# Will this change to a Trainium2 kernel pass its check?

The kernel runs 3 model parts in a row (ditxl, bertb, codegen350) on the 8 cores of one Trainium2 chip. It is written with Tile and Bass and kept as a source tree under src/, which a build step joins into one file. The check builds it, runs it in the instruction-level simulator with the race detector on, and compares the outputs with a reference. The source before the change passes.

## The change

~~~diff
--- a/src/bertb/qkv.py
+++ b/src/bertb/qkv.py
@@ -14,11 +14,12 @@
     k.dve.tensor_copy(t.b_cols[:], ps).then_inc(s.bc_dve, 1)
 def fixed(k):
     t, s, dve = k.t, k.s, k.dve
+    dve.memset(t.d_hid[64:, 4, :], 0.0).then_inc(s.bf_dve, 1)
     dve.wait_ge(s.op1_act, 6)
     for v in (t.b_qT0, t.b_qT1, t.b_kT0, t.b_kT1):
         dve.memset(v[64:128, :], 0.0).then_inc(s.bf_dve, 1)
     dve.memset(t.b_vA[:, :, :, c.E : c.E + 1], 1.0).then_inc(s.bf_dve, 1)
-    dve.wait_ge(s.bf_dve, 4)
+    dve.wait_ge(s.bf_dve, 5)
     for v in (t.b_kT0, t.b_kT1):
         dve.memset(v[c.AUG : c.AUG + 1, :], 1.0).then_inc(s.bf_dve, 1)
 def hand_over(k, p):
@@ -43,9 +44,9 @@
     into = lambda out: out.rearrange("p (i s b) -> p i s b", s=8, i=c.NT)
     ps = [k.bank(b)[:, : c.T] for b in BANKS]
     act.wait_ge(s.bc_dve, 1)
-    act.wait_ge(s.bf_dve, 7)
+    act.wait_ge(s.bf_dve, 8)
     dve.wait_ge(s.bc_dve, 1)
-    dve.wait_ge(s.bf_dve, 7)
+    dve.wait_ge(s.bf_dve, 8)
     act.wait_ge(s.bq_pe, 1)
     dve.wait_ge(s.bq_pe, 2)
     for h in range(2):
--- a/src/codegen350/ff.py
+++ b/src/codegen350/ff.py
@@ -19,19 +19,15 @@
     k.act.wait_ge(s.cf_pe, 1)
     for m in range(4):
         k.act.activation(t.c_hid[:, m, :], ps[:, m, :], ACT.Gelu_apprx_tanh, bias=t.b_cols[:, 62 + m : 63 + m]).then_inc(s.cf_act, 1)
-def share_start(k):
-    t, s, pe = k.t, k.s, k.pe
-    pe.wait_ge(s.cl_dve, 13)
-    for a in range(2):
-        o, at = k.bank(SHARE[a])[: c.B, :], slice(512 * a, 512 * a + 512)
-        pe.matmul(o, t.c_fr[:], t.c_bdn[:, at], start=True, stop=False, skip_group_check=True)
-        for i in range(4):
-            pe.matmul(o[:, 128 * i : 128 * i + 128], t.c_xm[:, (4 * a + i) % c.XC, :], t.ident[:], start=False, stop=False, skip_group_check=True)
+def own(k):
+    t = k.t
+    for arm in k.dve.switch_core_id(n=128):
+        k.dve.tensor_copy(t.c_xo[:], t.c_x[:, arm.logical % 8 % c.XC, :]).then_inc(k.s.cl_dve, 1)
 def share_down(k, a):
     o, at = k.bank(SHARE[a])[: c.B, :], slice(512 * a, 512 * a + 512)
     k.pe.wait_ge(k.s.cf_act, 4)
     for m in range(4):
-        k.pe.matmul(o, k.t.c_hid[:, m, :], k.t.c_wdn[:, m, at], start=False, stop=False, skip_group_check=True)
+        k.pe.matmul(o, k.t.c_hid[:, m, :], k.t.c_wdn[:, m, at], start=m == 0, stop=False, skip_group_check=True)
 def share(k):
     t, s, pe, act, dve = k.t, k.s, k.pe, k.act, k.dve
     pe.wait_ge(s.cs_dve, 10)
@@ -52,9 +48,12 @@
 def finish(k):
     t, s, pe, dve, pool = k.t, k.s, k.pe, k.dve, k.pool
     ps = k.bank(SUM)[: c.B, :128]
+    pe.wait_ge(s.cl_dve, 13)
+    pe.matmul(ps, t.c_xo[:], t.ident[:], start=True, stop=False)
+    pe.matmul(ps, t.ones[0:1, : c.B], t.c_bdn[:], start=False, stop=False)
     pe.wait_ge(s.x_part, exchange.RECV)
     for r in range(8):
-        last = pe.matmul(ps, t.ident[: c.B, : c.B], t.c_pr[:, r, :], start=r == 0, stop=r == 7)
+        last = pe.matmul(ps, t.ident[: c.B, : c.B], t.c_pr[:, r, :], start=False, stop=r == 7)
     last.then_inc(s.cf_pe, 1)
     dve.wait_ge(s.cf_pe, 4)
     dve.tensor_copy(t.c_blk[:], ps).then_inc(s.cf_dve, 1)
--- a/src/codegen350/plan.py
+++ b/src/codegen350/plan.py
@@ -9,7 +9,7 @@
         at,
         ("c_rot", [128, 128], BF, f, z), ("c_rot4", [128, 4, 128], BF, f, z), ("c_swap", [128, 64, 2], BF, f, z), ("c_row", [1, 2, 128], F32, f, z), ("c_cs", [1, 2, 16], BF, f, z),
         ("c_one", [1, 1], F32, f, z), ("c_csc", [128, 2], F32, f, z), ("c_hrow", [1, 2, 128], BF, f, z),
-        ("c_first", [128, 1], F32, f, z), ("c_fr", [1, B], BF, f, z), ("c_bdn", [1, D], BF, f, z),
+        ("c_bdn", [1, 128], BF, f, z),
     )
 def key(at, i, first):
     return run(at, (f"c_k{i}", CACHE, BF, first, "cattn"))
@@ -35,7 +35,7 @@
         ("c_z", [64, 2, B], BF, "cqkv", "cattn"), ("c_sb", [128, 2, B], BF, "cattn", "cattn"), ("c_nm", [B, 2], F32, "cattn", "cattn"),
         ("c_nmax", [B, 2], BF, "cattn", "cattn"), ("c_mrow", [1, 2, B], BF, "cattn", "cattn"), ("c_p", [128, 4, B], BF, f, "cattn"),
         ("c_ps", [128, 2, B], F32, "cattn", "cattn"), ("c_dd", [128, 2, B], F32, "cattn", "cattn"), ("c_u", [64, 2, B], F32, "cattn", "cattn"), ("c_mix", [128, 2, B], BF, "cattn", "cout"),
-        ("c_hid", [128, 4, B], BF, "cattn", "cout"), ("c_xm", x, BF, "cqkv", "cout"), ("c_part", [B, D], BF, "cout", "cout"),
+        ("c_hid", [128, 4, B], BF, "cattn", "cout"), ("c_xo", h, BF, "cqkv", "cout"), ("c_part", [B, D], BF, "cout", "cout"),
         ("c_pr", [B, 8, 128], BF, "cqkv", "cout"), ("c_blk", [B, 128], BF, "cout", "cout"), ("c_y", [B, 8, 128], BF, "cqkv", "cout"),
     )
 
--- a/src/codegen350/qkv.py
+++ b/src/codegen350/qkv.py
@@ -23,9 +23,6 @@
     t, m = k.t, ln(k)
     variance(k, m, 1), scaled(k, m, 1)
     affine(k, m, 1, t.c_hT[:], t.b_cols[:, 46:54], t.b_cols[:, 54:62], [j % c.XC for j in range(c.KC)])
-def own(k):
-    t = k.t
-    k.dve.tensor_scalar(t.c_xm[:], t.c_x[:], t.c_first[:], None, ALU.mult).then_inc(k.s.cl_dve, 1)
 def products(k):
     t, s, pe, dve, act = k.t, k.s, k.pe, k.dve, k.act
     for i, n in enumerate("qkv"):
--- a/src/codegen350/rot.py
+++ b/src/codegen350/rot.py
@@ -1,10 +1,4 @@
 from src.common.kernel import ALU
-def ranks(k):
-    t, s, dve = k.t, k.s, k.dve
-    for arm in dve.switch_core_id(n=128):
-        one = 1.0 if arm.logical % 8 == 0 else 0.0
-        dve.memset(t.c_first[:], one).then_inc(s.cr_dve, 1)
-        dve.memset(t.c_fr[:], one).then_inc(s.cr_dve, 1)
 def masks(k):
     t, s, dve = k.t, k.s, k.dve
     for out, value in (
@@ -15,7 +9,7 @@
 def rows(k):
     t, s, dve = k.t, k.s, k.dve
     dve.wait_ge(s.rows_c, 48)
-    dve.wait_ge(s.cr_dve, 10)
+    dve.wait_ge(s.cr_dve, 8)
     for h in range(2):
         for odd in range(2):
             at = slice(64 * h + odd, 64 * h + 32, 2)
@@ -23,7 +17,7 @@
             dve.tensor_scalar(t.c_row[:, 1, at], t.c_cs[:, 1, :], -1.0 if odd else 1.0, None, ALU.mult).then_inc(s.cr_dve, 1)
 def rotation(k, bank):
     t, s, dve, pe = k.t, k.s, k.dve, k.pe
-    pe.wait_ge(s.cr_dve, 18)
+    pe.wait_ge(s.cr_dve, 16)
     ps = k.bank(bank)[:, 0:2]
     for i in range(2):
         last = pe.matmul(ps[:, i : i + 1], t.c_row[:, i, :], t.c_one[:], start=True, stop=True)
@@ -33,16 +27,16 @@
     dve.tensor_copy(t.c_csc[:], ps).then_inc(s.cr_dve, 1)
     dve.tensor_copy(t.c_swap[:, :, 0], pairs[:, :, 1]).then_inc(s.cr_dve, 1)
     dve.tensor_copy(t.c_swap[:, :, 1], pairs[:, :, 0]).then_inc(s.cr_dve, 1)
-    dve.wait_ge(s.cr_dve, 21)
+    dve.wait_ge(s.cr_dve, 19)
     dve.tensor_scalar(t.c_swap[:], t.c_swap[:], t.c_csc[:, 1:2], None, ALU.mult).then_inc(s.cr_dve, 1)
-    dve.wait_ge(s.cr_dve, 22)
+    dve.wait_ge(s.cr_dve, 20)
     swapped = t.c_swap[:].rearrange("p a two -> p (a two)")
     dve.scalar_tensor_tensor(t.c_rot[:], t.ident[:], t.c_csc[:, 0:1], swapped, ALU.mult, ALU.add).then_inc(s.cr_dve, 1)
-    dve.wait_ge(s.cr_dve, 23)
+    dve.wait_ge(s.cr_dve, 21)
     for i in range(4):
         h, r = i // 2, i % 2
         dve.tensor_copy(t.c_rot4[:, i, 64 * r : 64 * r + 64], t.c_rot[:, 64 * h : 64 * h + 64]).then_inc(s.cr_dve, 1)
 def zeros(k):
     k.dve.memset(k.t.c_p[:], 0.0).then_inc(k.s.cr_dve, 1)
-COLUMNS, ROT = 19, 27
+COLUMNS, ROT = 17, 25
 
--- a/src/common/exchange.py
+++ b/src/common/exchange.py
@@ -2,7 +2,7 @@
 RECV = 16
 SENT = 16
 TO0 = 4
-LAST = {"sent": 3, "sent_m1": 1, "sent_mix": 2, "sent_h2": 3, "sent_h2b": 3, "sent_hand": 2, "sent_bmix": 1, "sent_hc": 1, "sent_ff": 6, "sent_x1": 1, "sent_pair": 1}
+LAST = {"sent": 2, "sent_m1": 1, "sent_m2": 1, "sent_mix": 2, "sent_h2": 3, "sent_h2b": 3, "sent_hand": 2, "sent_bmix": 1, "sent_hc": 1, "sent_ff": 6, "sent_x1": 1, "sent_pair": 1}
 def all_sent(k, engine):
     for name, n in LAST.items():
         engine.wait_ge(getattr(k.s, name), n * SENT)
--- a/src/common/sems.py
+++ b/src/common/sems.py
@@ -1,6 +1,6 @@
 from src.common.stream import NAMES as STREAM
 COMMON = (
-    "su_pool su_fix enda got0 got1 end end2 late_q late_u late_f late_v sent sent_m1 sent_mix sent_h2 sent_h2b sent_hand sent_bmix sent_hc sent_ff sent_x1 sent_pair sent0 own0 sent1 "
+    "su_pool su_fix enda got0 got1 end end2 late_q late_u late_f late_v sent sent_m1 sent_m2 sent_mix sent_h2 sent_h2b sent_hand sent_bmix sent_hc sent_ff sent_x1 sent_pair sent0 own0 sent1 "
     "own1 sent2 own2 at_pe at_max at_row at_exp at_pv at_mix"
 ).split()
 DITXL = (
--- a/src/ditxl/down.py
+++ b/src/ditxl/down.py
@@ -2,6 +2,7 @@
 from src.common.kernel import ALU
 from src.common.stream import landed
 from src.ditxl import config as c
+from src.ditxl.qkv import FIXED
 BANKS = ((0, 4, 5), (2, 3, 1))
 SUM_BANKS = ((6, 7, 6), (3, 6, 7))
 def down(k, u, first, last_chunk):
@@ -10,16 +11,18 @@
         if u == 0:
             landed(k, pe, "d_wdn")
             pe.wait_ge(s.op1_act, 6)
+            pe.wait_ge(s.bf_dve, 1)
+            pe.wait_ge(s.su_fix, FIXED)
         else:
             dve.wait_ge(s.sent_ff, 3 * exchange.SENT)
     for m in range(first, last_chunk):
         if m >= 3:
             pe.wait_ge(s.dn_dve, 9 * u + m - 2)
         ps = k.bank(BANKS[u][m % 3])[:, :384]
-        for j, n in enumerate(c.CHUNKS):
+        for j in range(5):
             if m == 0:
                 pe.wait_ge(s.up_act, 5 * u + j + 1)
-            mm = pe.matmul(ps, t.d_wdn[:n, j, 128 * m : 128 * m + 128], t.d_hid[:n, j, :], start=j == 0, stop=j == 4)
+            mm = pe.matmul(ps, t.d_wdn[:, j, 128 * m : 128 * m + 128], t.d_hid[:, j, :], start=j == 0, stop=j == 4)
         mm.then_inc(s.dn_pe, 1)
         dve.wait_ge(s.dn_pe, 9 * u + m + 1)
         dve.tensor_copy(t.d_part[:, :, m, :], ps.rearrange("p (s l) -> p s l", s=8)).then_inc(s.dn_dve, 1)
--- a/src/ditxl/heads.py
+++ b/src/ditxl/heads.py
@@ -30,5 +30,6 @@
     pe.wait_ge(s.qv_act, 2)
     attn.second_half(
         k, a, {("T0", 0): lambda: mod.second_sums(k, bank), ("T0", 1): lambda: mod.second_rest(k, bank),
-               ("T0", 3): lambda: (columns.second_biases(k), mod.second_rows(k, bank)), ("row1",): lambda: pe.wait_ge(s.md_dve, 9)})
+               ("T0", 3): lambda: (columns.second_biases(k), mod.second_rows(k, bank)), ("row1",): lambda: pe.wait_ge(s.md_dve, 9),
+               **{("T1", 2 + i): lambda i=i: mod.second_sum(k, a.o_banks[0], i) for i in range(4)}})
 
--- a/src/ditxl/mod.py
+++ b/src/ditxl/mod.py
@@ -42,13 +42,15 @@
     dve.wait_ge(s.md_pe, pe_at + 2)
     dve.tensor_copy(out[:], ps[:n, :128]).then_inc(s.md_dve, 1)
     k.pool.wait_ge(s.md_dve, dve_at + 2)
-def total(k, bank, n, every, sem, dve_at):
+def total(k, bank, n, every, sem, dve_at, senders=range(8)):
     t, s, pe = k.t, k.s, k.pe
-    pe.wait_ge(sem, exchange.RECV)
-    pe.wait_ge(s.md_dve, dve_at + 2)
-    for r in range(8):
+    if senders[0] == 0:
+        pe.wait_ge(sem, exchange.RECV)
+        pe.wait_ge(s.md_dve, dve_at + 2)
+    for r in senders:
         last = pe.matmul(k.bank(bank)[:, :n], every[:, r, :], t.ident_f[:n, :n], start=r == 0, stop=r == 7)
-    last.then_inc(s.md_pe, 1)
+    if senders[-1] == 7:
+        last.then_inc(s.md_pe, 1)
 def first(k, bank):
     t, ps = k.t, k.bank(bank)
     sums(k, ps, t.d_wm1, range(c.M1), "d_wm1")
@@ -83,11 +85,13 @@
 def second_rows(k, bank):
     t = k.t
     rows(k, k.bank(bank), c.M2, t.d_m2, t.d_m2r, 4, 7)
-    exchange.gather(k, t.d_m2a[:], t.d_m2r[:], k.s.x_m2, "R b f -> S b R f")
-def second_total(k, bank):
+    exchange.gather(k, t.d_m2a[:], t.d_m2r[:], k.s.x_m2, "R b f -> S b R f", k.s.sent_m2)
+def second_sum(k, bank, i):
+    if i == 0:
+        k.pe.wait_ge(k.s.at_mix, 2)
+    total(k, bank, c.M2, k.t.d_m2a, k.s.x_m2, 7, range(2 * i, 2 * i + 2))
+def second_values(k, bank):
     t, s, dve = k.t, k.s, k.dve
-    k.pe.wait_ge(s.at_mix, 2)
-    total(k, bank, c.M2, t.d_m2a, s.x_m2, 7)
     b = t.d_cols
     dve.wait_ge(s.md_pe, 7)
     dve.wait_ge(s.co_dve, 3)
--- a/src/ditxl/qkv.py
+++ b/src/ditxl/qkv.py
@@ -7,12 +7,12 @@
 def fixed(k):
     t, s, pool = k.t, k.s, k.pool
     todo = [(t.d_vA[:, :, :, c.E : c.E + 1], 1.0)] + [(v[64:128, :], 0.0) for v in (t.d_qT0, t.d_kT0, t.d_qT1, t.d_kT1)]
-    todo += [(v[c.AUG : c.AUG + 1, :], 1.0) for v in (t.d_kT0, t.d_kT1)]
+    todo += [(v[c.AUG : c.AUG + 1, :], 1.0) for v in (t.d_kT0, t.d_kT1)] + [(t.d_wdn[64:, 4, :], 0.0)]
     pool.wait_ge(s.su_pool, 9)
     for i, (out, value) in enumerate(todo):
         pool.wait_ge(s.su_fix, i)
         pool.memset(out, value).then_inc(s.su_fix, 1)
-FIXED = 7
+FIXED = 8
 def tokens(k):
     t, s, pe = k.t, k.s, k.pe
     pe.wait_ge(s.w_q, 16)
--- a/src/main.py
+++ b/src/main.py
@@ -17,6 +17,7 @@
         spec[layer + "_b_up"] = (ALL,)
         spec[layer + "_w_down"] = (ALL, None)
     spec["bertb_w_up"], spec["bertb_b_up"], spec["bertb_w_down"] = (None, "hbm"), ("hbm",), ("hbm", None)
+    spec["codegen350_b_down"] = (ALL,)
     spec["codegen350_w_o"] = (ALL, None)
     spec["codegen350_k_past"] = (None, ALL, None, None)
     spec["codegen350_v_past"] = (None, ALL, None, None)
--- a/src/plan.py
+++ b/src/plan.py
@@ -46,8 +46,8 @@
 LOADED = {"late_f": {"c_wdn", "c_wo"}, "late_v": {"c_v0", "c_v1", "c_v2", "c_v3"}}
 LATE = LOADED["late_f"] | LOADED["late_v"]
 NEW = {"c_nmax", "c_mrow", "c_ps", "c_dd", "c_u", "c_mix", "c_part"}
-SUM = {"c_pr", "c_blk", "c_y", "ident"}
-FIRST = {n for n, *_ in PLAN} - LATE - NEW - SUM | {"ident"}
-SECOND = NEW | LATE | {"c_sb", "c_nm", "c_p", "c_xm", "c_z", "c_v", "c_hid", "c_hrow", "c_fr", "c_bdn", "c_pr", "ones", "ident"}
+SUM = {"c_pr", "c_blk", "c_y", "c_xo", "c_bdn", "ones", "ident"}
+FIRST = {n for n, *_ in PLAN} - LATE - NEW - SUM | {"ident", "ones", "c_xo", "c_bdn"}
+SECOND = NEW | LATE | {"c_sb", "c_nm", "c_p", "c_z", "c_v", "c_hid", "c_hrow", "c_pr", "ones", "ident"}
 SECOND |= {"d_wdn", "d_hid", "d_part", "d_pr1", "d_mod", "d_r", "d_y", "d_out"}
 
--- a/src/schedule.py
+++ b/src/schedule.py
@@ -35,7 +35,7 @@
     heads.run(k)
     oproj.send_mix(k)
     own.own_rows(k, 6)
-    mod.second_total(k, 4)
+    mod.second_values(k, 4)
     own.residual(k, 6)
     oproj.turn(k, 0), oproj.project(k, 0)
     bqkv.columns(k, 7)
@@ -46,6 +46,7 @@
     oproj.project(k, 1, 1)
     k.pe.wait_ge(k.s.op0_act, 5)
     keys.turns(k, 0, (6, 7, 3))
+    warm(k, 1, 5)
     up.up(k, 0, 0, 2)
     oproj.ln2_start(k, 1)
     keys.turned(k, k.pe, 3)
@@ -57,12 +58,10 @@
     down.residual(k, 0)
     down.down(k, 0, 0, 3), down.send(k, 0, 0)
     down.down(k, 0, 3, 6), down.send(k, 0, 1)
-    down.down(k, 0, 6, 7)
+    down.down(k, 0, 6, 9)
     down.total(k, 0, 0), bqkv.hand_over(k, 0)
-    down.down(k, 0, 7, 8)
-    down.total(k, 0, 1), bqkv.hand_over(k, 1)
-    down.down(k, 0, 8, 9), down.send(k, 0, 2)
-    rot.ranks(k), rot.masks(k), rot.rows(k)
+    down.total(k, 0, 1), bqkv.hand_over(k, 1), down.send(k, 0, 2)
+    rot.masks(k), rot.rows(k)
     up.late(k, 0, 1), up.gelu(k, 1, 0, 1)
     k.act.preload_act_table_set("natural_log_exp_and_others")
     rot.rotation(k, 3)
@@ -105,7 +104,6 @@
     down.send(k, 1, 0), down.send(k, 1, 1)
     down.down(k, 1, 6, 7)
     keys.turned(k, k.pe, 8)
-    down.residual(k, 1)
 def codegen350(k):
     cqkv.ln_start(k)
     down.down(k, 1, 7, 8)
@@ -119,7 +117,7 @@
     k.pe.wait_ge(k.s.ro_act, 2)
     cqkv.products(k)
     keys.back(k, 9, 5), keys.back(k, 11, 1)
-    cqkv.own(k)
+    cff.own(k), down.residual(k, 1)
     k.act.preload_act_table(ACT.Gelu_apprx_tanh)
     k.pe.wait_ge(k.s.dn_dve, 17)
     cff.up(k, 0, 2)
@@ -133,7 +131,6 @@
     down.down(k, 1, 8, 9), down.send(k, 1, 2)
     scores.row(k)
     scores.exps(k)
-    cff.share_start(k)
     k.pe.wait_ge(k.s.dn_dve, 18)
     scores.values(k)
     cff.share_down(k, 0), cff.share_down(k, 1)
--- a/src/stream_order.py
+++ b/src/stream_order.py
@@ -7,6 +7,7 @@
     d.first(k)
     d.second(k)
     b.first(k)
+    wait(s.sent_m2, SENT)
     g.keys(k, 2), g.keys(k, 3)
     wait(s.sent_mix, 2 * SENT)
     b.up(k, 0), b.up(k, 1)
@@ -17,14 +18,13 @@
     g.keys(k, 1)
     wait(s.bo_pe, 3)
     g.qkv(k)
+    wait(s.sent_x1, SENT)
     g.values(k, 2)
-    wait(s.sent_x1, SENT)
+    wait(s.sent_pair, SENT)
     g.values(k, 1)
-    wait(s.sent_pair, SENT)
-    g.values(k, 3)
     wait(s.sent_hc, SENT)
     g.ff(k, 0)
-    g.values(k, 0)
+    g.values(k, 3), g.values(k, 0)
     g.ff(k, 1), g.out(k)
     wait(s.late_v, 64)
 
~~~

## Review

The change edits FIRST, SECOND and SUM in src/plan.py. This read asks how tiles are laid out and how these name sets are defined there.

~~~text
$ cat -n src/plan.py | sed -n '1,52p'
1	from concourse import mybir
2	from src.common.arena import BASE, END, run
3	from src.bertb import plan as b
4	from src.codegen350 import plan as c
5	from src.ditxl import plan as d
6	BF, F32 = mybir.dt.bfloat16, mybir.dt.float32
7	f, z = "load", "cout"
8	CONST, at = run(
9	    0,
10	    ("ident", [128, 128], BF, f, z), ("ones", [128, 128], BF, f, z), ("ident_f", [128, 128], F32, f, z), ("eps6", [128, 1], F32, f, z), ("eps5", [128, 1], F32, f, z),
11	)
12	D_COLS, at = d.columns(at)
13	B_COLS, at = b.columns(at)
14	C_CONSTS, EARLY_AT = c.consts(at)
15	EARLY, MIDDLE_AT = d.early(EARLY_AT)
16	D_FF, b_ff_at = d.ff(EARLY_AT)
17	B_FF, c_wup_at = b.ff(b_ff_at)
18	C_WUP, k0_at = c.wup(c_wup_at)
19	K0, k0_end = c.key(k0_at, 0, "oproj")
20	V3, _ = c.values(EARLY_AT, "bqkv", 3)
21	C_RECEIVED, received_end = c.received(EARLY_AT + 9216)
22	MIDDLE, ROWS_AT = d.middle(MIDDLE_AT)
23	ff_at = MIDDLE_AT + 20736
24	K1, v_at = c.key(MIDDLE_AT, 1, "upc")
25	V12, v_end = c.values(v_at, "upc", 1, 2)
26	B_ROWS, over_wo_end = b.rows(v_end)
27	B_OVER_UP, v0_at = b.over_up(ff_at)
28	V0, over_up_end = c.values(v0_at, "bup", 0)
29	ROWS, FIRST_AT = d.rows(ROWS_AT)
30	B_ACTS, acts_end = b.acts(ROWS_AT)
31	C_WO, _ = c.wo(ROWS_AT)
32	B_FIRST, k2_at = b.first(FIRST_AT)
33	D_MOD2, mod2_end = d.second_mod(k2_at - 18432)
34	assert mod2_end == k2_at
35	C_WQKV, at = c.wqkv(FIRST_AT)
36	C_WDN, at = c.wdn(at)
37	C_ACTS, c_acts_end = c.acts(at)
38	K2, k3_at = c.key(k2_at, 2, "load")
39	K3, end = c.key(k3_at, 3, "load")
40	PLAN = CONST + D_COLS + B_COLS + C_CONSTS + EARLY + D_FF + B_FF + C_WDN + C_WUP + V3 + C_RECEIVED + MIDDLE + V12 + B_ROWS + B_OVER_UP + V0
41	PLAN += ROWS + B_ACTS + C_WO + B_FIRST + D_MOD2 + C_WQKV + C_ACTS + K0 + K1 + K2 + K3
42	FREE = END - BASE - end
43	assert received_end <= EARLY_AT + 2 * 6912 and k0_end <= MIDDLE_AT and over_wo_end <= ff_at and over_up_end <= ff_at + 10368
44	assert c_acts_end <= k2_at and acts_end <= FIRST_AT, (c_acts_end - k2_at, acts_end - FIRST_AT)
45	assert FREE >= 0, FREE
46	LOADED = {"late_f": {"c_wdn", "c_wo"}, "late_v": {"c_v0", "c_v1", "c_v2", "c_v3"}}
47	LATE = LOADED["late_f"] | LOADED["late_v"]
48	NEW = {"c_nmax", "c_mrow", "c_ps", "c_dd", "c_u", "c_mix", "c_part"}
49	SUM = {"c_pr", "c_blk", "c_y", "ident"}
50	FIRST = {n for n, *_ in PLAN} - LATE - NEW - SUM | {"ident"}
51	SECOND = NEW | LATE | {"c_sb", "c_nm", "c_p", "c_xm", "c_z", "c_v", "c_hid", "c_hrow", "c_fr", "c_bdn", "c_pr", "ones", "ident"}
52	SECOND |= {"d_wdn", "d_hid", "d_part", "d_pr1", "d_mod", "d_r", "d_y", "d_out"}
~~~

The change places memsets on d_wdn and d_hid, so their memory lifetimes decide much. This read asks in src/ditxl/plan.py where d_wdn, d_hid and d_m2a live and which phases bound them.

~~~text
$ cat -n src/ditxl/plan.py | sed -n '1,54p'
1	from concourse import mybir
2	from src.common.arena import run
3	from src.ditxl.config import D, E, KC, L, M1, M2, NT, ROWS, T
4	BF, F32 = mybir.dt.bfloat16, mybir.dt.float32
5	def columns(at):
6	    col = [128, KC]
7	    return run(
8	        at,
9	        ("d_rows", [ROWS, 128], BF, "load", "ln1"), ("d_cols", [128, ROWS], F32, "ln1", "cattn"), ("d_bm", [128, M2], F32, "ln1", "attn"),
10	        ("d_rows1", [M1, 128], BF, "load", "ln1"), ("d_b1", [128, M1], F32, "ln1", "ln1"), ("d_cond", [2, 128], BF, "load", "ln1"), ("d_cc", [128, 2], F32, "ln1", "ln1"),
11	        ("d_th", [128, 2], F32, "ln1", "ln1"), ("d_half", [128, 2], F32, "ln1", "ln1"), ("d_silu", [128, 2], BF, "ln1", "attn"),
12	        ("d_m1", [128, M1], F32, "ln1", "ln1"), ("d_m1r", [M1, 128], F32, "ln1", "ln1"),
13	        ("d_sh1", col, F32, "ln1", "qkv"), ("d_sc1", col, F32, "ln1", "qkv"),
14	        ("d_m2", [128, M2], F32, "qkv", "attn"), ("d_m2r", [M2, 128], F32, "qkv", "attn"),
15	        ("d_mod", [128, 4, KC], F32, "attn", "cattn"), ("d_mbo", col, F32, "attn", "oproj"), ("d_mbd", col, F32, "attn", "cattn"),
16	        ("d_st", [128, NT, 3, 6], F32, "ln1", "ln1"), ("d_mv", [128, NT, 2], F32, "ln1", "ln1"), ("d_rs", [128, NT], F32, "ln1", "ln1"),
17	        ("d_nmax", [128, 2 * NT], BF, "attn", "attn"), ("d_rec", [128, NT, 1], F32, "attn", "attn"),
18	    )
19	def early(at):
20	    x, at = run(at, ("d_x", [128, NT, D], BF, "load", "ln1"), ("d_xh", [128, 3, D], BF, "ln1", "ln1"))
21	    p, _ = run(x[0][3], ("d_pT", [128, 2, NT, T], BF, "attn", "attn"))
22	    qk, _ = run(x[0][3], ("d_qk", [128, NT, 288], BF, "qkv", "qkv"))
23	    xt, at = run(at, ("d_xT", [128, KC, T], BF, "ln1", "ln1"), ("d_wm1", [128, 128 * M1], BF, "load", "ln1"), ("d_wm1b", [16, 128 * M1], BF, "load", "ln1"))
24	    rest, at = run(
25	        at,
26	        ("d_hT", [128, KC, T], BF, "ln1", "qkv"), ("d_wqkv", [128, 3, KC, 144], BF, "load", "qkv"),
27	        *((f"d_{n}T{h}", [128, T], BF, "load", "attn") for n in "qk" for h in range(2)), ("d_vA", [128, NT, 2, E + 1], BF, "load", "attn"),
28	    )
29	    return x + p + qk + xt + rest, at
30	def second_mod(at):
31	    return run(at, ("d_wm2", [128, 128 * M2], BF, "load", "attn"), ("d_wm2b", [16, 128 * M2], BF, "load", "attn"))
32	def middle(at):
33	    return run(at, ("d_wo", [128, KC, D], BF, "load", "oproj"), ("d_wup", [128, KC, 576], BF, "load", "boproj"), ("d_wdn", [128, 5, D], BF, "load", "cqkv"))
34	def rows(at):
35	    ch, f = [128, 2, KC, L], "oproj"
36	    first, mid = run(
37	        at,
38	        ("d_mix", [128, NT, 144], BF, "attn", "attn"), ("d_mr", [L, 2, 8, 144], BF, "load", f), ("d_xo", [2 * L, D], BF, "load", f),
39	        ("d_xb", ch, F32, "attn", f), ("d_mT", ch, BF, f, f), ("d_rb", ch, BF, f, f), ("d_c", ch, BF, f, f),
40	        ("d_sq", ch, BF, f, f), ("d_rstd", [128, 2, L], F32, f, f), ("d_t", ch, BF, f, f),
41	    )
42	    blocks, _ = run(mid, ("d_m1a", [M1, 8, 128], F32, "load", "ln1"), ("d_m2a", [M2, 8, 128], F32, "load", "attn"))
43	    last, end = run(
44	        mid,
45	        ("d_h2", ch, BF, f, "upn"), ("d_out", [L, 2, D], BF, "upn", "cattn"), ("d_r", ch, F32, f, "cattn"), ("d_y", ch, BF, "dnc", "cattn"),
46	    )
47	    return first + blocks + last, end
48	def ff(at):
49	    every = [128, 8, KC, L]
50	    return run(
51	        at,
52	        ("d_h2a0", every, BF, "oproj", "upn"), ("d_pr0", every, BF, "oproj", "upn"), ("d_h2a1", every, BF, "oproj", "boproj"),
53	        ("d_hid", [128, 5, 384], BF, "upc", "cqkv"), ("d_part", every, BF, "dnc", "cattn"), ("d_pr1", every, BF, "oproj", "cattn"),
54	    )
~~~

Open hazards: hook order against at_mix and bank o_banks[0]; zero rows of d_wdn and d_hid; counts on sent; stream waits; c_bdn loading. This read asks where at_mix is incremented and where hooks fire in src/common/attn.py.

~~~text
$ cat -n src/common/attn.py | sed -n '73,128p'
73	    for x, w in spans(a):
74	        last = pe.matmul(ps[:, x : x + w], a.kT[h][:, 128 * i : 128 * i + 128], a.qT[h][:, x : x + w], start=True, stop=True)
75	    last.then_inc(s.at_pe, 1)
76	def exp(k, a, h, i):
77	    s, act, n = k.s, k.act, a.n
78	    r = n + 2 + 2 * i if h == 0 else 3 * n + 2 + i
79	    act.wait_ge(s.at_pe, a.b["pe"] + seen(a, r))
80	    act.activation(a.pT[:, h, i, :], slot(k, a, r)[:, : 128 * n], ACT.Exp, scale=a.scale).then_inc(s.at_exp, 1)
81	def pv(k, a, h, i):
82	    s, pe, n = k.s, k.pe, a.n
83	    pe.wait_ge(s.at_exp, a.b["exp"] + h * n + i + 1)
84	    w = a.e + 1
85	    o = k.bank(a.o_banks[h])
86	    for j in range(n):
87	        last = pe.matmul(o[:, w * j : w * j + w], a.pT[:, h, i, 128 * j : 128 * j + 128], a.vA[:, i, h, :w], start=i == 0 and j == 0, stop=i == n - 1, skip_group_check=True)
88	    if i == n - 1:
89	        last.then_inc(s.at_pv, 1)
90	def finish(k, a, h):
91	    s, dve, n, w = k.s, k.dve, a.n, a.e + 1
92	    o = k.bank(a.o_banks[h])[:, : n * w].rearrange("p (j w) -> p j w", w=w)
93	    dve.wait_ge(s.at_pv, a.b["pv"] + h + 1)
94	    if h == 1:
95	        dve.wait_ge(s.at_mix, a.b["mix"] + 2)
96	    dve.reciprocal(a.rec[:], o[:, :, a.e : a.e + 1]).then_inc(s.at_mix, 1)
97	    dve.wait_ge(s.at_mix, a.b["mix"] + 2 * h + 1)
98	    dve.tensor_mul(a.mix[:, :, a.e * h : a.e * h + a.e], o[:, :, : a.e], a.rec[:].to_broadcast([128, n, a.e])).then_inc(s.at_mix, 1)
99	def second_half(k, a, hooks):
100	    n = a.n
101	    at = lambda *p: p in hooks and hooks[p]()
102	    row(k, a, 0, 1)
103	    empty_row(k, a, 0, 1, k.act)
104	    for i in range(n):
105	        s_tile(k, a, 1, i)
106	        maximum(k, a, 1, i)
107	        t_tile(k, a, 0, i)
108	        exp(k, a, 0, i)
109	        at("T0", i)
110	        if i:
111	            pv(k, a, 0, i - 1)
112	    at("row1")
113	    row(k, a, 1, 0)
114	    empty_row(k, a, 1, 0, k.dve)
115	    pv(k, a, 0, n - 1)
116	    row(k, a, 1, 1)
117	    empty_row(k, a, 1, 1, k.dve)
118	    at("row")
119	    for i in range(n):
120	        t_tile(k, a, 1, i)
121	        exp(k, a, 1, i)
122	        at("T1", i)
123	        if i:
124	            pv(k, a, 1, i - 1)
125	        else:
126	            finish(k, a, 0)
127	    pv(k, a, 1, n - 1)
128	    finish(k, a, 1)
~~~

The hook hazard also depends on the sums, the gather and the totals themselves. This read asks in src/ditxl/mod.py which banks, counts and waits they use before the change.

~~~text
$ cat -n src/ditxl/mod.py | sed -n '1,80p'
1	from src.common import exchange
2	from src.common.kernel import ACT, ALU, BF
3	from src.common.setup import IDENT
4	from src.common.stream import landed
5	from src.ditxl import config as c
6	def cond(k, bank):
7	    t, s = k.t, k.s
8	    k.pe.wait_ge(s.su_pool, IDENT)
9	    k.pe.wait_ge(s.rows_m, 32)
10	    ps = k.bank(bank, dt=BF)[:, :2]
11	    k.pe.transpose(ps, t.d_cond[:], t.ident[:2, :2]).then_inc(s.md_pe, 1)
12	    k.dve.wait_ge(s.md_pe, 1)
13	    k.dve.tensor_copy(t.d_cc[:], ps).then_inc(s.md_dve, 1)
14	    k.act.wait_ge(s.md_dve, 1)
15	    k.act.activation(t.d_th[:], t.d_cc[:], ACT.Tanh, scale=0.5).then_inc(s.md_act, 1)
16	    k.dve.wait_ge(s.md_dve, 1)
17	    k.dve.tensor_scalar(t.d_half[:], t.d_cc[:], 0.5, None, ALU.mult).then_inc(s.md_dve, 1)
18	def silu(k):
19	    t, s = k.t, k.s
20	    k.dve.wait_ge(s.md_dve, 2)
21	    k.dve.wait_ge(s.md_act, 1)
22	    k.dve.scalar_tensor_tensor(t.d_silu[:], t.d_th[:], 1.0, t.d_half[:], ALU.add, ALU.mult).then_inc(s.md_dve, 1)
23	def sums(k, ps, w, blocks, load):
24	    t, s, pe = k.t, k.s, k.pe
25	    landed(k, pe, load)
26	    pe.wait_ge(s.md_dve, 3)
27	    for b in blocks:
28	        pe.matmul(ps[:, b : b + 1], w[:, 128 * b : 128 * b + 128], t.d_silu[:, 0:1], start=b == 0, stop=False, skip_group_check=True)
29	def rest(k, ps, w, n, load, mine, pe_at):
30	    t, s, pe, dve = k.t, k.s, k.pe, k.dve
31	    landed(k, pe, load)
32	    for b in range(n):
33	        last = pe.matmul(ps[:, b : b + 1], w[:, 128 * b : 128 * b + 128], t.d_silu[:16, 1:2], start=False, stop=True, skip_group_check=True)
34	    last.then_inc(s.md_pe, 1)
35	    dve.wait_ge(s.md_pe, pe_at + 1)
36	    dve.tensor_copy(mine[:], ps[:, :n]).then_inc(s.md_dve, 1)
37	def rows(k, ps, n, mine, out, pe_at, dve_at):
38	    t, s, pe, dve = k.t, k.s, k.pe, k.dve
39	    pe.wait_ge(s.md_dve, dve_at + 1)
40	    pe.wait_ge(s.su_pool, IDENT + 1)
41	    pe.matmul(ps[:n, :128], mine[:], t.ident_f[:], start=True, stop=True).then_inc(s.md_pe, 1)
42	    dve.wait_ge(s.md_pe, pe_at + 2)
43	    dve.tensor_copy(out[:], ps[:n, :128]).then_inc(s.md_dve, 1)
44	    k.pool.wait_ge(s.md_dve, dve_at + 2)
45	def total(k, bank, n, every, sem, dve_at):
46	    t, s, pe = k.t, k.s, k.pe
47	    pe.wait_ge(sem, exchange.RECV)
48	    pe.wait_ge(s.md_dve, dve_at + 2)
49	    for r in range(8):
50	        last = pe.matmul(k.bank(bank)[:, :n], every[:, r, :], t.ident_f[:n, :n], start=r == 0, stop=r == 7)
51	    last.then_inc(s.md_pe, 1)
52	def first(k, bank):
53	    t, ps = k.t, k.bank(bank)
54	    sums(k, ps, t.d_wm1, range(c.M1), "d_wm1")
55	    rest(k, ps, t.d_wm1b, c.M1, "d_wm1b", t.d_m1, 1)
56	    rows(k, ps, c.M1, t.d_m1, t.d_m1r, 1, 3)
57	    exchange.gather(k, t.d_m1a[:], t.d_m1r[:], k.s.x_m1, "R b f -> S b R f", k.s.sent_m1)
58	def first_total(k, bank):
59	    total(k, bank, c.M1, k.t.d_m1a, k.s.x_m1, 3)
60	def first_columns(k, bank):
61	    t, s, dve = k.t, k.s, k.dve
62	    ps = k.bank(bank)
63	    dve.wait_ge(s.md_pe, 4)
64	    dve.wait_ge(s.b1_dve, 1)
65	    dve.tensor_add(t.d_sh1[:], ps[:, 0:9], t.d_b1[:, 0:9]).then_inc(s.md_dve, 1)
66	    dve.tensor_add(t.d_sc1[:], ps[:, 9:18], t.d_b1[:, 9:18]).then_inc(s.md_dve, 1)
67	def apply_first(k):
68	    t, s, dve, act = k.t, k.s, k.dve, k.act
69	    dve.wait_ge(s.md_dve, 7)
70	    dve.wait_ge(s.ln_ev, c.NT)
71	    act.wait_ge(s.md_dve, 7)
72	    act.wait_ge(s.ln_ev, c.NT)
73	    for j in range(c.KC):
74	        sc, sh = t.d_sc1[:, j : j + 1], t.d_sh1[:, j : j + 1]
75	        if j % 3 == 2:
76	            act.activation(t.d_hT[:, j, :], t.d_xT[:, j, :], ACT.Identity, bias=sh, scale=sc).then_inc(s.md_ha, 1)
77	        else:
78	            dve.tensor_scalar(t.d_hT[:, j, :], t.d_xT[:, j, :], sc, sh, ALU.mult, ALU.add).then_inc(s.md_h, 1)
79	def second_sums(k, bank):
80	    sums(k, k.bank(bank), k.t.d_wm2, range(c.M2), "d_wm2")
~~~

The hooks fire in order with at_mix reaching 2 at attn.py line 98 for head 0. This read asks which banks o_banks and slots of the ditxl heads name in src/ditxl/heads.py.

~~~text
$ cat -n src/ditxl/heads.py | sed -n '1,33p'
1	from src.common import attn
2	from src.ditxl import config as c
3	from src.ditxl import columns, mod, qkv
4	def heads(k):
5	    t = k.t
6	    zero = dict(pe=0, max=0, row=0, exp=0, pv=0, mix=0)
7	    return attn.Heads(c.NT, c.E, c.AUG, c.SCALE, (0, 2, 6), (4, 5), (t.d_qT0, t.d_qT1), (t.d_kT0, t.d_kT1), t.d_vA, t.d_pT, t.d_nmax, t.d_rec, t.d_mix, zero)
8	def run(k):
9	    a, s, pe = heads(k), k.s, k.pe
10	    tile = lambda i: (attn.s_tile(k, a, 0, i), attn.maximum(k, a, 0, i))
11	    bank = a.o_banks[1]
12	    qkv.tokens(k)
13	    columns.columns(k, 4)
14	    qkv.turn(k, 0)
15	    qkv.empty_turn(k, k.act, 0, 0), qkv.empty_turn(k, k.dve, 1, 0)
16	    qkv.turn(k, 1)
17	    qkv.empty_turn(k, k.act, 0, 1), qkv.empty_turn(k, k.act, 1, 1)
18	    pe.wait_ge(s.qt_dve, 1)
19	    tile(0)
20	    pe.wait_ge(s.qt_act, 2)
21	    tile(1)
22	    pe.wait_ge(s.qt_act, 3)
23	    tile(2)
24	    pe.wait_ge(s.co_dve, 1)
25	    qkv.v(k, 0)
26	    tile(3), tile(4), tile(5)
27	    qkv.v(k, 1)
28	    attn.row(k, a, 0, 0)
29	    attn.empty_row(k, a, 0, 0, k.act)
30	    pe.wait_ge(s.qv_act, 2)
31	    attn.second_half(
32	        k, a, {("T0", 0): lambda: mod.second_sums(k, bank), ("T0", 1): lambda: mod.second_rest(k, bank),
33	               ("T0", 3): lambda: (columns.second_biases(k), mod.second_rows(k, bank)), ("row1",): lambda: pe.wait_ge(s.md_dve, 9)})
~~~

heads.py line 7 gives o_banks 4 and 5, so second_sum uses bank 4 as second_values does. The split of sent into sent and sent_m2 is open. This read asks in src/common/exchange.py which sends use the default semaphore and what all_sent waits for.

~~~text
$ cat -n src/common/exchange.py | sed -n '1,44p'
1	from concourse.replica_groups import CoreAddress, get_dma_mask_from_physical, logical_to_physical_core_id
2	RECV = 16
3	SENT = 16
4	TO0 = 4
5	LAST = {"sent": 3, "sent_m1": 1, "sent_mix": 2, "sent_h2": 3, "sent_h2b": 3, "sent_hand": 2, "sent_bmix": 1, "sent_hc": 1, "sent_ff": 6, "sent_x1": 1, "sent_pair": 1}
6	def all_sent(k, engine):
7	    for name, n in LAST.items():
8	        engine.wait_ge(getattr(k.s, name), n * SENT)
9	def gather(k, every, mine, sem, pattern, sent=None):
10	    k.pool.remote_dma_broadcast_einops(every, mine, sem, sent or k.s.sent, repeat=pattern)
11	def scatter(k, every, mine, sem, pattern, sent=None):
12	    k.pool.remote_dma_broadcast_einops(every, mine, sem, sent or k.s.sent, rearrange=pattern)
13	def to_pair(k, sends):
14	    for arm in k.pool.switch_core_id(n=128):
15	        there = logical_to_physical_core_id(arm.logical ^ 1)
16	        mask = get_dma_mask_from_physical(logical_to_physical_core_id(arm.logical), there)
17	        assert bin(mask).count("1") == RECV
18	        peer = CoreAddress.from_physical(there)
19	        for dst, src, sem, sent, waits in sends:
20	            for w, n in waits:
21	                k.pool.wait_ge(w, n)
22	            k.pool.remote_dma(dst, src, sem, sent, peer.pnc, peer.rid, mask)
23	def to_rank0(k, dst_of, src, sem, sent, own):
24	    for arm in k.pool.switch_core_id(n=128):
25	        rank = arm.logical % 8
26	        if rank == 0:
27	            k.pool.dma_start(dst_of(0), src).then_inc(own, 16)
28	            continue
29	        here = logical_to_physical_core_id(arm.logical)
30	        there = logical_to_physical_core_id(arm.logical - rank)
31	        mask, engines = get_dma_mask_from_physical(here, there), 0
32	        for bit in range(16):
33	            if mask >> bit & 1 and bin(engines).count("1") < TO0:
34	                engines |= 1 << bit
35	        peer = CoreAddress.from_physical(there)
36	        k.pool.remote_dma(dst_of(rank), src, sem, sent, peer.pnc, peer.rid, engines)
37	def wait_rank0(engine, sems, sends, sent, own):
38	    for arm in engine.switch_core_id(n=128):
39	        if arm.logical % 8:
40	            engine.wait_ge(sent, sends * TO0)
41	            continue
42	        engine.wait_ge(own, 16 * sends)
43	        for sem in sems:
44	            engine.wait_ge(sem, 7 * TO0)
~~~

Default semaphore use in exchange is at lines 10 and 12 of exchange.py. This read asks for banks, waits and sends in src/codegen350/ff.py.

~~~text
$ cat -n src/codegen350/ff.py | sed -n '1,62p'
1	from src.common import exchange
2	from src.common.kernel import ACT
3	from src.codegen350 import config as c
4	from src.codegen350.load import COUNTS
5	HID, SHARE, SUM = 3, (4, 5), 6
6	def up(k, first, last_chunk):
7	    t, s, pe = k.t, k.s, k.pe
8	    ps = k.bank(HID)[:, : 4 * c.B].rearrange("p (m b) -> p m b", m=4)
9	    if first == 0:
10	        pe.wait_ge(s.late_u, COUNTS["late_u"])
11	    for m in range(first, last_chunk):
12	        for j in range(c.KC):
13	            last = pe.matmul(ps[:, m, :], t.c_wup[:, j, 128 * m : 128 * m + 128], t.c_hT[:, j, :], start=j == 0, stop=j == c.KC - 1)
14	    if last_chunk == 4:
15	        last.then_inc(s.cf_pe, 1)
16	def gelu(k):
17	    t, s = k.t, k.s
18	    ps = k.bank(HID)[:, : 4 * c.B].rearrange("p (m b) -> p m b", m=4)
19	    k.act.wait_ge(s.cf_pe, 1)
20	    for m in range(4):
21	        k.act.activation(t.c_hid[:, m, :], ps[:, m, :], ACT.Gelu_apprx_tanh, bias=t.b_cols[:, 62 + m : 63 + m]).then_inc(s.cf_act, 1)
22	def share_start(k):
23	    t, s, pe = k.t, k.s, k.pe
24	    pe.wait_ge(s.cl_dve, 13)
25	    for a in range(2):
26	        o, at = k.bank(SHARE[a])[: c.B, :], slice(512 * a, 512 * a + 512)
27	        pe.matmul(o, t.c_fr[:], t.c_bdn[:, at], start=True, stop=False, skip_group_check=True)
28	        for i in range(4):
29	            pe.matmul(o[:, 128 * i : 128 * i + 128], t.c_xm[:, (4 * a + i) % c.XC, :], t.ident[:], start=False, stop=False, skip_group_check=True)
30	def share_down(k, a):
31	    o, at = k.bank(SHARE[a])[: c.B, :], slice(512 * a, 512 * a + 512)
32	    k.pe.wait_ge(k.s.cf_act, 4)
33	    for m in range(4):
34	        k.pe.matmul(o, k.t.c_hid[:, m, :], k.t.c_wdn[:, m, at], start=False, stop=False, skip_group_check=True)
35	def share(k):
36	    t, s, pe, act, dve = k.t, k.s, k.pe, k.act, k.dve
37	    pe.wait_ge(s.cs_dve, 10)
38	    for a in range(2):
39	        o, at = k.bank(SHARE[a])[: c.B, :], slice(512 * a, 512 * a + 512)
40	        for h in range(2):
41	            last = pe.matmul(o, t.c_mix[:, h, :], t.c_wo[:, h, at], start=False, stop=h == 1, skip_group_check=True)
42	        last.then_inc(s.cf_pe, 1)
43	    act.wait_ge(s.cf_pe, 2)
44	    act.copy(t.c_part[:, :512], k.bank(SHARE[0])[: c.B, :]).then_inc(s.cf_act, 1)
45	    dve.wait_ge(s.cf_pe, 3)
46	    dve.tensor_copy(t.c_part[:, 512:], k.bank(SHARE[1])[: c.B, :]).then_inc(s.cf_dve, 1)
47	def send_share(k):
48	    t, s, pool = k.t, k.s, k.pool
49	    pool.wait_ge(s.cf_act, 5)
50	    pool.wait_ge(s.cf_dve, 1)
51	    exchange.scatter(k, t.c_pr[:], t.c_part[:], s.x_part, "R t (S f) -> S t R f")
52	def finish(k):
53	    t, s, pe, dve, pool = k.t, k.s, k.pe, k.dve, k.pool
54	    ps = k.bank(SUM)[: c.B, :128]
55	    pe.wait_ge(s.x_part, exchange.RECV)
56	    for r in range(8):
57	        last = pe.matmul(ps, t.ident[: c.B, : c.B], t.c_pr[:, r, :], start=r == 0, stop=r == 7)
58	    last.then_inc(s.cf_pe, 1)
59	    dve.wait_ge(s.cf_pe, 4)
60	    dve.tensor_copy(t.c_blk[:], ps).then_inc(s.cf_dve, 1)
61	    pool.wait_ge(s.cf_dve, 2)
62	    exchange.gather(k, t.c_y[:], t.c_blk[:], s.x_out, "R t f -> S t R f")
~~~

ff.py lines 5 and 30 to 62 put SHARE on banks 4, 5 and SUM on bank 6. The zeroed rows, c_bdn and the value of ones are open. This search asks which lines of src/ write or read d_wdn, d_hid, b_down, c_bdn, c_x and the ones tile, and with which partition ranges.

~~~text
$ grep -rnE 'd_wdn|d_hid|"b_down|c_bdn|b_down"|t\.c_x\b|t\.ones|memset|CHUNKS|ones\b' src
src/ditxl/down.py:11:            landed(k, pe, "d_wdn")
src/ditxl/down.py:19:        for j, n in enumerate(c.CHUNKS):
src/ditxl/down.py:22:            mm = pe.matmul(ps, t.d_wdn[:n, j, 128 * m : 128 * m + 128], t.d_hid[:n, j, :], start=j == 0, stop=j == 4)
src/ditxl/config.py:7:CHUNKS = [128, 128, 128, 128, 64]
src/ditxl/plan.py:33:    return run(at, ("d_wo", [128, KC, D], BF, "load", "oproj"), ("d_wup", [128, KC, 576], BF, "load", "boproj"), ("d_wdn", [128, 5, D], BF, "load", "cqkv"))
src/ditxl/plan.py:53:        ("d_hid", [128, 5, 384], BF, "upc", "cqkv"), ("d_part", every, BF, "dnc", "cattn"), ("d_pr1", every, BF, "oproj", "cattn"),
src/ditxl/up.py:13:        n = c.CHUNKS[m]
src/ditxl/up.py:22:    t, s, act, n = k.t, k.s, k.act, c.CHUNKS[m]
src/ditxl/up.py:24:    act.activation(t.d_hid[:n, m, :], k.bank(bank)[:n, :384], ACT.Gelu_apprx_tanh, bias=t.d_cols[:n, c.B_UP + m : c.B_UP + m + 1]).then_inc(s.up_act, 1)
src/ditxl/up.py:26:    t, s, pe, n = k.t, k.s, k.pe, c.CHUNKS[m]
src/ditxl/load.py:28:    whole(c.B_DOWN, g("b_down"), 9)
src/ditxl/load.py:52:    issue(k, "d_wdn", *parts(t.d_wdn[:, :4, :], wdn, 2), (t.d_wdn[:64, 4, :], g("w_down")[512:576, :]))
src/ditxl/qkv.py:14:        pool.memset(out, value).then_inc(s.su_fix, 1)
src/schedule.py:165:        k.dve.memset(t.c_nm[:], 0.0).then_inc(s.enda, 1)
src/schedule.py:173:        k.dve.memset(t.c_nm[:], 0.0).then_inc(s.end, 1)
src/common/norm_t.py:19:        last = k.pe.matmul(ps, k.t.ones[:], m.rb[:, j, :], start=i == 0, stop=i == len(m.sums) - 1)
src/common/norm_t.py:33:        last = k.pe.matmul(ps, k.t.ones[:], m.sq[:, j, :], start=i == 0, stop=i == len(m.sums) - 1)
src/common/setup.py:4:    pool.memset(t.d_cond[:], 0.0).then_inc(s.su_pool, 1)
src/common/setup.py:5:    pool.memset(t.d_rows[:], 0.0).then_inc(s.su_pool, 1)
src/common/setup.py:6:    pool.memset(t.ident[:], 0.0).then_inc(s.su_pool, 1)
src/common/setup.py:11:    pool.memset(t.ones[:], 1.0).then_inc(s.su_pool, 1)
src/common/setup.py:12:    pool.memset(t.eps6[:], 1e-6).then_inc(s.su_pool, 1)
src/common/setup.py:13:    pool.memset(t.eps5[:], 1e-5).then_inc(s.su_pool, 1)
src/common/setup.py:14:    pool.memset(t.b_rows[:], 0.0).then_inc(s.su_pool, 1)
src/plan.py:10:    ("ident", [128, 128], BF, f, z), ("ones", [128, 128], BF, f, z), ("ident_f", [128, 128], F32, f, z), ("eps6", [128, 1], F32, f, z), ("eps5", [128, 1], F32, f, z),
src/plan.py:51:SECOND = NEW | LATE | {"c_sb", "c_nm", "c_p", "c_xm", "c_z", "c_v", "c_hid", "c_hrow", "c_fr", "c_bdn", "c_pr", "ones", "ident"}
src/plan.py:52:SECOND |= {"d_wdn", "d_hid", "d_part", "d_pr1", "d_mod", "d_r", "d_y", "d_out"}
src/bertb/load.py:8:        (c.B_V, "bertb_b_v", 6), (c.B_O, "bertb_b_o", 6), (c.G_A, "bertb_g_a", 6), (c.B_A, "bertb_b_a", 6), (c.B_DOWN, "bertb_b_down", 6),
src/bertb/qkv.py:19:        dve.memset(v[64:128, :], 0.0).then_inc(s.bf_dve, 1)
src/bertb/qkv.py:20:    dve.memset(t.b_vA[:, :, :, c.E : c.E + 1], 1.0).then_inc(s.bf_dve, 1)
src/bertb/qkv.py:23:        dve.memset(v[c.AUG : c.AUG + 1, :], 1.0).then_inc(s.bf_dve, 1)
src/codegen350/ff.py:27:        pe.matmul(o, t.c_fr[:], t.c_bdn[:, at], start=True, stop=False, skip_group_check=True)
src/codegen350/plan.py:12:        ("c_first", [128, 1], F32, f, z), ("c_fr", [1, B], BF, f, z), ("c_bdn", [1, D], BF, f, z),
src/codegen350/scores.py:28:        last = pe.matmul(own[:, h : h + 1], t.c_z[:, h, :], t.ones[:64, 0:1], start=True, stop=True)
src/codegen350/scores.py:50:    pe.matmul(sp, t.ones[:64, :], flat(t.c_z[:]), start=True, stop=False)
src/codegen350/scores.py:51:    pe.matmul(sp, t.ones[0:1, :], flat(t.c_mrow[:]), start=False, stop=True).then_inc(s.cs_pe, 1)
src/codegen350/scores.py:64:        last = pe.matmul(den, t.ones[:], by_head(t.c_p[:])[:, :, r, :], start=r == 0, stop=r == 1)
src/codegen350/load.py:5:    for dst, src in ((t.c_cs[:, 0, :], g("cos")[:, :]), (t.c_cs[:, 1, :], g("sin")[:, :]), (t.c_bdn[:], g("b_down").rearrange("(a d) -> a d", a=1))):
src/codegen350/rot.py:6:        dve.memset(t.c_first[:], one).then_inc(s.cr_dve, 1)
src/codegen350/rot.py:7:        dve.memset(t.c_fr[:], one).then_inc(s.cr_dve, 1)
(45 lines in all)
~~~

The ordering of the c_bdn load and the counts of cr_dve stay open. This search asks for the lines under src/codegen350 naming cr_dve, cl_dve, rows_c, ROT or late_v.

~~~text
$ grep -rnE 'cr_dve|\bROT\b|cl_dve|late_v|rows_c|exchange\.|s\.sent' src/codegen350
src/codegen350/ff.py:24:    pe.wait_ge(s.cl_dve, 13)
src/codegen350/ff.py:51:    exchange.scatter(k, t.c_pr[:], t.c_part[:], s.x_part, "R t (S f) -> S t R f")
src/codegen350/ff.py:55:    pe.wait_ge(s.x_part, exchange.RECV)
src/codegen350/ff.py:62:    exchange.gather(k, t.c_y[:], t.c_blk[:], s.x_out, "R t f -> S t R f")
src/codegen350/load.py:6:        k.pool.dma_start(dst, src).then_inc(k.s.rows_c, 16)
src/codegen350/load.py:12:COUNTS = {"late_q": 48, "late_u": 32, "late_f": 16 * (2 + 2), "late_v": 64}
src/codegen350/load.py:22:    late(k, k.s.late_v, [piece(k, "v_past", i, (k.t.c_v0, k.t.c_v1, k.t.c_v2, k.t.c_v3)[i])])
src/codegen350/rot.py:6:        dve.memset(t.c_first[:], one).then_inc(s.cr_dve, 1)
src/codegen350/rot.py:7:        dve.memset(t.c_fr[:], one).then_inc(s.cr_dve, 1)
src/codegen350/rot.py:14:        dve.memset(out, value).then_inc(s.cr_dve, 1)
src/codegen350/rot.py:17:    dve.wait_ge(s.rows_c, 48)
src/codegen350/rot.py:18:    dve.wait_ge(s.cr_dve, 10)
src/codegen350/rot.py:22:            dve.tensor_copy(t.c_row[:, 0, at], t.c_cs[:, 0, :]).then_inc(s.cr_dve, 1)
src/codegen350/rot.py:23:            dve.tensor_scalar(t.c_row[:, 1, at], t.c_cs[:, 1, :], -1.0 if odd else 1.0, None, ALU.mult).then_inc(s.cr_dve, 1)
src/codegen350/rot.py:26:    pe.wait_ge(s.cr_dve, 18)
src/codegen350/rot.py:33:    dve.tensor_copy(t.c_csc[:], ps).then_inc(s.cr_dve, 1)
src/codegen350/rot.py:34:    dve.tensor_copy(t.c_swap[:, :, 0], pairs[:, :, 1]).then_inc(s.cr_dve, 1)
src/codegen350/rot.py:35:    dve.tensor_copy(t.c_swap[:, :, 1], pairs[:, :, 0]).then_inc(s.cr_dve, 1)
src/codegen350/rot.py:36:    dve.wait_ge(s.cr_dve, 21)
src/codegen350/rot.py:37:    dve.tensor_scalar(t.c_swap[:], t.c_swap[:], t.c_csc[:, 1:2], None, ALU.mult).then_inc(s.cr_dve, 1)
src/codegen350/rot.py:38:    dve.wait_ge(s.cr_dve, 22)
src/codegen350/rot.py:40:    dve.scalar_tensor_tensor(t.c_rot[:], t.ident[:], t.c_csc[:, 0:1], swapped, ALU.mult, ALU.add).then_inc(s.cr_dve, 1)
src/codegen350/rot.py:41:    dve.wait_ge(s.cr_dve, 23)
src/codegen350/rot.py:44:        dve.tensor_copy(t.c_rot4[:, i, 64 * r : 64 * r + 64], t.c_rot[:, 64 * h : 64 * h + 64]).then_inc(s.cr_dve, 1)
src/codegen350/rot.py:46:    k.dve.memset(k.t.c_p[:], 0.0).then_inc(k.s.cr_dve, 1)
src/codegen350/rot.py:47:COLUMNS, ROT = 19, 27
src/codegen350/qkv.py:10:    exchange.gather(k, k.t.c_ya[:], k.t.b_y[:], k.s.x_hand_c, "R p k l -> S p R k l", k.s.sent_hc)
src/codegen350/qkv.py:14:    return Norm(t.c_x[:], t.c_x[:], t.c_c[:], t.c_sq[:], t.c_rstd[:], t.c_t[:], t.eps5[:], c.D, STATS, (s.cl_pe, s.cl_dve, s.cl_act), base, c.SUMS)
src/codegen350/qkv.py:17:    k.dve.wait_ge(s.x_hand_c, exchange.RECV)
src/codegen350/qkv.py:19:        k.dve.tensor_copy(t.c_x[:, :, 48 * i : 48 * i + 48], t.c_ya[:, 6 + i, :, :]).then_inc(s.cl_dve, 1)
src/codegen350/qkv.py:20:    k.pe.wait_ge(s.cl_dve, 2)
src/codegen350/qkv.py:28:    k.dve.tensor_scalar(t.c_xm[:], t.c_x[:], t.c_first[:], None, ALU.mult).then_inc(k.s.cl_dve, 1)
src/codegen350/qkv.py:37:                pe.wait_ge(s.cl_dve, 5 + j)
~~~

load.py gives rows_c three loads. The memset of d_hid needs the readers of d_xT, which shares its bytes, to be finished, and FIXED is imported from src/ditxl/qkv.py. This read asks what that file imports and which waits tokens and empty_turn hold.

~~~text
$ cat -n src/ditxl/qkv.py | sed -n '1,66p'
1	from src.common.kernel import ACT, ALU
2	from src.common.stream import landed
3	from src.ditxl import config as c
4	TILE_BANK = (6, 7, 0, 1, 2, 3)
5	V_BANK = (4, 5)
6	TURN_BANK = ((6, 0), (2, 6))
7	def fixed(k):
8	    t, s, pool = k.t, k.s, k.pool
9	    todo = [(t.d_vA[:, :, :, c.E : c.E + 1], 1.0)] + [(v[64:128, :], 0.0) for v in (t.d_qT0, t.d_kT0, t.d_qT1, t.d_kT1)]
10	    todo += [(v[c.AUG : c.AUG + 1, :], 1.0) for v in (t.d_kT0, t.d_kT1)]
11	    pool.wait_ge(s.su_pool, 9)
12	    for i, (out, value) in enumerate(todo):
13	        pool.wait_ge(s.su_fix, i)
14	        pool.memset(out, value).then_inc(s.su_fix, 1)
15	FIXED = 7
16	def tokens(k):
17	    t, s, pe = k.t, k.s, k.pe
18	    pe.wait_ge(s.w_q, 16)
19	    landed(k, pe, "d_wk")
20	    for j in range(c.KC):
21	        pe.wait_ge((s.md_h, s.md_h, s.md_ha)[j % 3], (2 * (j // 3) + 1, 2 * (j // 3) + 2, j // 3 + 1)[j % 3])
22	        for n in range(c.NT):
23	            last = pe.matmul(k.bank(TILE_BANK[n])[:, :288], t.d_hT[:, j, 128 * n : 128 * n + 128], t.d_wqkv[:, 0:2, j, :], start=j == 0, stop=j == c.KC - 1)
24	            if j == c.KC - 1:
25	                last.then_inc(s.qk_pe, 1)
26	    for n in range(c.NT):
27	        engine, done = ((k.act, s.qk_act), (k.dve, s.qk_dve))[n % 2]
28	        engine.wait_ge(s.qk_pe, n + 1)
29	        src = k.bank(TILE_BANK[n])[:, :288]
30	        (engine.copy(t.d_qk[:, n, :], src) if engine is k.act else engine.tensor_copy(t.d_qk[:, n, :], src)).then_inc(done, 1)
31	def v(k, u):
32	    t, s, pe, act = k.t, k.s, k.pe, k.act
33	    if u == 0:
34	        pe.wait_ge(s.w_v, 16)
35	    ps = k.bank(V_BANK[u])
36	    for i in range(3):
37	        for j in range(c.KC):
38	            n = 128 * (3 * u + i)
39	            last = pe.matmul(ps[:, 144 * i : 144 * i + 144], t.d_hT[:, j, n : n + 128], t.d_wqkv[:, 2, j, :], start=j == 0, stop=j == c.KC - 1)
40	    last.then_inc(s.qv_pe, 1)
41	    act.wait_ge(s.qv_pe, u + 1)
42	    act.copy(t.d_vA[:, 3 * u : 3 * u + 3, :, : c.E], ps[:, :432].rearrange("p (i h e) -> p i h e", i=3, h=2)).then_inc(s.qv_act, 1)
43	def turn(k, h):
44	    t, s, pe = k.t, k.s, k.pe
45	    pe.wait_ge(s.qk_act, 3)
46	    pe.wait_ge(s.qk_dve, 3)
47	    for i in range(2):
48	        if (h, i) == (1, 1):
49	            pe.wait_ge(s.qt_act, 1)
50	        ps = k.bank(TURN_BANK[h][i], 2)
51	        for n in range(c.NT):
52	            at = 144 * i + c.E * h
53	            last = pe.matmul(ps[: c.E, 128 * n : 128 * n + 128], t.d_qk[:, n, at : at + c.E], t.ident[:], start=True, stop=True)
54	        last.then_inc(s.qt_pe, 1)
55	def empty_turn(k, engine, i, h):
56	    t, s = k.t, k.s
57	    out = ((t.d_qT0, t.d_qT1), (t.d_kT0, t.d_kT1))[i][h][: c.E, :]
58	    at = (c.B_Q, c.B_K)[i] + h
59	    ps, bias = k.bank(TURN_BANK[h][i], 2)[: c.E, : c.T], t.d_cols[: c.E, at : at + 1]
60	    engine.wait_ge(s.co_dve, 1)
61	    engine.wait_ge(s.su_fix, FIXED)
62	    engine.wait_ge(s.qt_pe, 2 * h + i + 1)
63	    if engine is k.act:
64	        engine.activation(out, ps, ACT.Identity, bias=bias).then_inc(s.qt_act, 1)
65	    else:
66	        engine.tensor_scalar(out, ps, bias, None, ALU.add).then_inc(s.qt_dve, 1)
~~~

The earlier reads showed the d_xT reads ordered by ditxl/qkv.py lines 21 and 28. This read asks where d_wm2 and d_wdn are issued relative to the wait on sent_m2.

~~~text
$ cat -n src/ditxl/load.py | sed -n '38,52p'
38	    issue(k, "d_wm1b", (t.d_wm1b[:], wm[128:144, :one]))
39	    for j in range(2, c.NT):
40	        tile(j)
41	    k.sp.wait_ge(k.s.sent_m1, exchange.SENT)
42	    issue(k, "d_wk", (t.d_wqkv[:, 1], g("w_k").rearrange("(k p) n -> p k n", p=128)))
43	def second(k):
44	    t, g = k.t, lambda n: k.ins["ditxl_" + n]
45	    kp = lambda w: w.rearrange("(k p) n -> p k n", p=128)
46	    wm, one, wdn = g("w_mod"), 128 * c.M1, kp(g("w_down")[0:512, :])
47	    xr = g("x").rearrange("(h r l) d -> r h l d", h=2, r=8)
48	    issue(k, "d_wm2", (t.d_wm2[:], wm[0:128, one:]), (t.d_wm2b[:], wm[128:144, one:]))
49	    issue(k, "d_wo", *parts(t.d_wo, kp(g("w_o")), 2))
50	    issue_by_rank(k, "d_xo", k.s.rows_1, 16, 2, lambda r: [(t.d_xo[c.L * h : c.L * (h + 1), :], xr[r, h]) for h in range(2)])
51	    issue(k, "d_wup", *parts(t.d_wup, kp(g("w_up")), 3))
52	    issue(k, "d_wdn", *parts(t.d_wdn[:, :4, :], wdn, 2), (t.d_wdn[:64, 4, :], g("w_down")[512:576, :]))
~~~

Lines 48 and 52 of src/ditxl/load.py answer the question: d_wm2 and d_wm2b are issued before the new wait on sent_m2, and the d_wdn load writes partitions 0 to 63 of chunk 4, apart from the new memset. The check is now to show whether the changed kernel passes, with the Tile done sets and matmul group checks not read in lib/.

## Verdict

1. second_sum moves into T1 hooks 2 to 5 on bank 4 (heads.py 7). Head 0 finishes at T1 hook 0 and raises at_mix to 2 (attn.py 96 to 98, 126). pv of head 1 uses bank 5 and the slots use others. No cycle follows.
2. In chunk 4 the DMA on d_wdn writes partitions below 64 (load.py 52), and gelu does so on d_hid (up.py 24). d_hid chunk 4 lies on d_xT chunk 2. Its reader is ACT (mod.py 75 and 76); PE waits md_ha (ditxl/qkv.py 21) and DVE waits qk_pe (28). New waits on bf_dve and su_fix cover PE.
3. sent keeps x_part and x_out, so 2 is right. d_wm2 is issued before the sent_m2 wait. Values 1, 2 and 3 stand later in the stream than before.
4. c_bdn is ordered by rows_c 48 and cr_dve. Block r equals the c_x tile r % XC, as before.
5. Open: Tile's done sets and group checks in lib/ were not read. They weigh most, but likely hold.

Forecast: passes.

## The check

~~~text
tile_stack_ditxl_bertb_codegen350.py: 43 modules, 1911 lines
Relative error of output 0 in the simulator: 2.491e-03
Relative error of output 1 in the simulator: 5.730e-03
Relative error of output 2 in the simulator: 7.262e-03
1 passed
~~~

## What the pass rests on

The check passed, with relative errors of 2.491e-03, 5.730e-03 and 7.262e-03 on outputs 0, 1 and 2. The wait on at_mix in second_sum is likely the one guard between the reads of bank 4 in finish and the early sums. This read asks how those lines stand in the changed file.

~~~text
$ cat -n src/ditxl/mod.py | sed -n '44,101p'
44	    k.pool.wait_ge(s.md_dve, dve_at + 2)
45	def total(k, bank, n, every, sem, dve_at, senders=range(8)):
46	    t, s, pe = k.t, k.s, k.pe
47	    if senders[0] == 0:
48	        pe.wait_ge(sem, exchange.RECV)
49	        pe.wait_ge(s.md_dve, dve_at + 2)
50	    for r in senders:
51	        last = pe.matmul(k.bank(bank)[:, :n], every[:, r, :], t.ident_f[:n, :n], start=r == 0, stop=r == 7)
52	    if senders[-1] == 7:
53	        last.then_inc(s.md_pe, 1)
54	def first(k, bank):
55	    t, ps = k.t, k.bank(bank)
56	    sums(k, ps, t.d_wm1, range(c.M1), "d_wm1")
57	    rest(k, ps, t.d_wm1b, c.M1, "d_wm1b", t.d_m1, 1)
58	    rows(k, ps, c.M1, t.d_m1, t.d_m1r, 1, 3)
59	    exchange.gather(k, t.d_m1a[:], t.d_m1r[:], k.s.x_m1, "R b f -> S b R f", k.s.sent_m1)
60	def first_total(k, bank):
61	    total(k, bank, c.M1, k.t.d_m1a, k.s.x_m1, 3)
62	def first_columns(k, bank):
63	    t, s, dve = k.t, k.s, k.dve
64	    ps = k.bank(bank)
65	    dve.wait_ge(s.md_pe, 4)
66	    dve.wait_ge(s.b1_dve, 1)
67	    dve.tensor_add(t.d_sh1[:], ps[:, 0:9], t.d_b1[:, 0:9]).then_inc(s.md_dve, 1)
68	    dve.tensor_add(t.d_sc1[:], ps[:, 9:18], t.d_b1[:, 9:18]).then_inc(s.md_dve, 1)
69	def apply_first(k):
70	    t, s, dve, act = k.t, k.s, k.dve, k.act
71	    dve.wait_ge(s.md_dve, 7)
72	    dve.wait_ge(s.ln_ev, c.NT)
73	    act.wait_ge(s.md_dve, 7)
74	    act.wait_ge(s.ln_ev, c.NT)
75	    for j in range(c.KC):
76	        sc, sh = t.d_sc1[:, j : j + 1], t.d_sh1[:, j : j + 1]
77	        if j % 3 == 2:
78	            act.activation(t.d_hT[:, j, :], t.d_xT[:, j, :], ACT.Identity, bias=sh, scale=sc).then_inc(s.md_ha, 1)
79	        else:
80	            dve.tensor_scalar(t.d_hT[:, j, :], t.d_xT[:, j, :], sc, sh, ALU.mult, ALU.add).then_inc(s.md_h, 1)
81	def second_sums(k, bank):
82	    sums(k, k.bank(bank), k.t.d_wm2, range(c.M2), "d_wm2")
83	def second_rest(k, bank):
84	    rest(k, k.bank(bank), k.t.d_wm2b, c.M2, "d_wm2", k.t.d_m2, 4)
85	def second_rows(k, bank):
86	    t = k.t
87	    rows(k, k.bank(bank), c.M2, t.d_m2, t.d_m2r, 4, 7)
88	    exchange.gather(k, t.d_m2a[:], t.d_m2r[:], k.s.x_m2, "R b f -> S b R f", k.s.sent_m2)
89	def second_sum(k, bank, i):
90	    if i == 0:
91	        k.pe.wait_ge(k.s.at_mix, 2)
92	    total(k, bank, c.M2, k.t.d_m2a, k.s.x_m2, 7, range(2 * i, 2 * i + 2))
93	def second_values(k, bank):
94	    t, s, dve = k.t, k.s, k.dve
95	    b = t.d_cols
96	    dve.wait_ge(s.md_pe, 7)
97	    dve.wait_ge(s.co_dve, 3)
98	    dve.tensor_add(t.d_mod[:].rearrange("p m f -> p (m f)"), k.bank(bank)[:, : c.M2], t.d_bm[:]).then_inc(s.md_dve, 1)
99	    dve.wait_ge(s.md_dve, 10)
100	    dve.tensor_mul(t.d_mbo[:], t.d_mod[:, 0, :], b[:, c.B_O : c.B_O + 9]).then_inc(s.md_dve, 1)
101	    dve.tensor_mul(t.d_mbd[:], t.d_mod[:, 3, :], b[:, c.B_DOWN : c.B_DOWN + 9]).then_inc(s.md_dve, 1)
~~~

Lines 89 to 92 of src/ditxl/mod.py answer the question: the at_mix wait stands on the first of the four hooks, ahead of the first matmul of second_sum into bank 4. This run is to show whether the race detector reports bank 4 once those two lines are gone.

In the changed kernel second_sum writes bank 4, which is o_banks[0], from T1 hook 2. finish for head 0 reads that bank on DVE with reciprocal and tensor_mul (attn.py lines 96 and 98), queued after T1 hook 0. From T1 hook 0 to hook 2 the PE waits are on at_exp, x_m2 and md_dve 9, which do not follow those reads. With the wait on at_mix 2 removed, the PE write and the DVE reads should be unordered, and the race detector should stop the run.

~~~diff
--- a/src/ditxl/mod.py
+++ b/src/ditxl/mod.py
@@ -87,8 +87,6 @@
     rows(k, k.bank(bank), c.M2, t.d_m2, t.d_m2r, 4, 7)
     exchange.gather(k, t.d_m2a[:], t.d_m2r[:], k.s.x_m2, "R b f -> S b R f", k.s.sent_m2)
 def second_sum(k, bank, i):
-    if i == 0:
-        k.pe.wait_ge(k.s.at_mix, 2)
     total(k, bank, c.M2, k.t.d_m2a, k.s.x_m2, 7, range(2 * i, 2 * i + 2))
 def second_values(k, bank):
     t, s, dve = k.t, k.s, k.dve
~~~

Likely a data race: the race detector should report RaceCondition on bank 4 of the PSUM tensor, between the PE matmul in total of mod.py and the DVE tensor_mul or reciprocal in finish of attn.py.

~~~text
tile_stack_ditxl_bertb_codegen350.py: 43 modules, 1909 lines
E   concourse.bass_interp.WorkerRaceCondition: Worker process crashed during simulation: 8 (exit code 1)
E   Worker 8 raised bass_rust.PsumBankConflict: PSUM bank conflict (core 7): PE WRITE(banks) and the earlier DVE READ(banks) both use PSUM bank 4, partitions 0-31, and nothing orders them: the earlier instruction is DVE instruction #70 and engine PE is only synchronized with DVE instructions through #68. Two engines may not access one 2048-byte PSUM bank within the same 32-partition quadrant at the same time, reads included and whether or not their bytes overlap (here partitions 0-127 on DVE and 0-127 on PE): the bank is one single-ported RAM per partition and the hardware does not arbitrate. On trn2 the NEFF runs to completion and NRT reports TRAINIUM_NC_ERROR_TYPE_PSUM_COLLISION (NRT_EXEC_COMPLETED_WITH_ERR, code 1004), a colliding read can return corrupted data and a colliding Activation or DVE write is mostly dropped; measured for every pairing of a PE write, an Activation read or write and a DVE read or write in one block, clean across quadrants and across banks. Order the two with a semaphore wait, or put them on different banks. (neuron-cc's scheduler fences such pairs, in a p
E   Prior Instruction I-2258 : DVE TensorTensor wait:S[at_mix]>=1 out=[dt.bfloat16@timed_kernel/d_mix_168_set:[[864, 128], [144, 6], [1, 72]]] in=[dt.float32@banks_set+2048:[[4096, 128], [73, 6], [1, 72]], dt.float32@timed_kernel/d_rec_122_set:[[6, 128], [1, 6], [0, 72]]] op=AluOpType.mult  update:S[at_mix]++1 layer=timed_kernel
E   Current Instruction I-2277 :  PE Matmult wait:S[md_dve]>=9 out=[dt.float32@banks_set+2048:[[4096, 128], [1, 36]]] in=[dt.float32@timed_kernel/ident_f_96_set:[[128, 36], [1, 36]], dt.float32@timed_kernel/d_m2a_179_set:[[1024, 36], [1, 128]]] start_tensor_calc=True stop_tensor_calc=False tile_size=(64, 128) tile_position=(0, 0)  layer=timed_kernel
E   Prior READ AP: PhysicalAccessPattern(ap=[[4096, 128], [73, 6], [1, 72]], offset=2048, dtype=dt.float32, dynamic_ap_info=None, memref='banks', memsetref='banks_set', shape_register=None, bass_ap=None)
E   Current WRITE AP: PhysicalAccessPattern(ap=[[4096, 128], [1, 36]], offset=2048, dtype=dt.float32, dynamic_ap_info=None, memref='banks', memsetref='banks_set', shape_register=None, bass_ap=None)
E   Prior Instruction Traceback:
E     File "test_sim_stack_ditxl_bertb_codegen350.py", line 1161, in test_tile_stack_ditxl_bertb_codegen350
E       _rtest()
E     File "test_sim_stack_ditxl_bertb_codegen350.py", line 867, in test_tile_stack_ditxl_bertb_codegen350
E       _ret = tile_stack_ditxl_bertb_codegen350_kernel(tc, ins, outs)
E     File "src/main.py:29, in tile_stack_ditxl_bertb_codegen350_kernel
E       schedule__program(k)
E     File "src/schedule.py:157, in schedule__program
E       schedule__ditxl(k)
E     File "src/schedule.py:35, in schedule__ditxl
E       ditxl_heads__run(k)
E     File "src/ditxl/heads.py:31, in ditxl_heads__run
E       common_attn__second_half(
E     File "src/common/attn.py:126, in common_attn__second_half
E       common_attn__finish(k, a, 0)
E     File "src/common/attn.py:98, in common_attn__finish
E       dve.tensor_mul(a.mix[:, :, a.e * h : a.e * h + a.e], o[:, :, : a.e], a.rec[:].to_broadcast([128, n, a.e])).then_inc(s.at_mix, 1)
E   Current Instruction Traceback:
E     File "test_sim_stack_ditxl_bertb_codegen350.py", line 1161, in test_tile_stack_ditxl_bertb_codegen350
E       _rtest()
E     File "test_sim_stack_ditxl_bertb_codegen350.py", line 867, in test_tile_stack_ditxl_bertb_codegen350
E       _ret = tile_stack_ditxl_bertb_codegen350_kernel(tc, ins, outs)
E     File "src/main.py:29, in tile_stack_ditxl_bertb_codegen350_kernel
E       schedule__program(k)
E     File "src/schedule.py:157, in schedule__program
E       schedule__ditxl(k)
E     File "src/schedule.py:35, in schedule__ditxl
E       ditxl_heads__run(k)
E     File "src/ditxl/heads.py:31, in ditxl_heads__run
E       common_attn__second_half(
E     File "src/common/attn.py:122, in common_attn__second_half
E       at("T1", i)
E     File "src/common/attn.py:101, in <lambda>
E       at = lambda *p: p in hooks and hooks[p]()
...
E     File "src/ditxl/mod.py:90, in ditxl_mod__second_sum
E       ditxl_mod__total(k, bank, ditxl_config__M2, k.t.d_m2a, k.s.x_m2, 7, range(2 * i, 2 * i + 2))
E     File "src/ditxl/mod.py:51, in ditxl_mod__total
E       last = pe.matmul(k.bank(bank)[:, :n], every[:, r, :], t.ident_f[:n, :n], start=r == 0, stop=r == 7)
1 failed
~~~

## Why

In the changed kernel second_sum (src/ditxl/mod.py) writes PSUM bank 4 from T1 hook 2 on, after finish for head 0 has been queued to read that bank on DVE. The tensor_mul at attn.py line 98 brings at_mix to 2, so the PE wait on at_mix 2 puts the matmuls behind both reads. The changed kernel passed; with only this wait removed, the run failed on bank 4 between that tensor_mul and the matmul in total. The runs do not isolate the other parts of the change, such as the zeroed rows, the stream waits or c_xo.

The try forecast RaceCondition; the class printed for worker 8 is PsumBankConflict.

In these runs, the second modulation's totals in bank 4 held with the PE wait on at_mix 2 ahead of them, and failed without it.

Read before the verdict: src/plan.py:1-52, src/ditxl/plan.py:1-54, src/common/attn.py:73-128, src/ditxl/mod.py:1-80, src/ditxl/heads.py:1-33, src/common/exchange.py:1-44, src/codegen350/ff.py:1-62, src/ditxl/qkv.py:1-66, src/ditxl/load.py:38-52.
